# Will this change to a Trainium2 kernel pass its check?

The kernel runs 4 model parts in a row (deberta, vae, musicgen, opt350) on the 8 cores of one Trainium2 chip. It is written with Tile and Bass and kept as a source tree under src/, which a build step joins into one file. The check builds it, runs it in the instruction-level simulator with the race detector on, and compares the outputs with a reference. The source before the change passes.

## The change

~~~diff
--- a/src/common/arena.py
+++ b/src/common/arena.py
@@ -36,7 +36,11 @@
 def plan(bufs, stages):
     at = {s: i for i, s in enumerate(stages)}
     size, span = (lambda b: b.bytes() * b.copies), (lambda b: at[b.last] - at[b.first])
-    keys = [lambda b: (-size(b), at[b.first]), lambda b: (-span(b), -size(b)), lambda b: -size(b) * (1 + span(b)), lambda b: (at[b.first], -size(b))]
+    keys = [
+        lambda b: (-size(b), at[b.first]), lambda b: (-size(b), -at[b.last]), lambda b: (-size(b), -span(b)),
+        lambda b: (-span(b), -size(b)), lambda b: -size(b) * (1 + span(b)), lambda b: -size(b) * (4 + span(b)),
+        lambda b: (at[b.first], -size(b)), lambda b: (-at[b.last], -size(b)),
+    ]
     top, offsets = min((_first_fit(sorted(bufs, key=k), at) for k in keys), key=lambda r: r[0])
     assert top <= LIMIT, f"SBUF plan needs {top} bytes of {LIMIT}"
     for b in bufs:
--- a/src/deberta/attention.py
+++ b/src/deberta/attention.py
@@ -1,6 +1,6 @@
 from src.common.events import Events
 from src.common.kit import ACT, ALU, BF16, F32
-from src.deberta import biases
+from src.deberta import biases, jobs
 from src.deberta.config import KB, S
 CHUNKS = ((0, 512), (512, 512), (1024, 256))
 UNITS = [(h, m) for m in range(5) for h in (0, 1)] + [(2, m) for m in range(5)]
@@ -8,13 +8,15 @@
 PAIRS = [tuple(range(u, min(u + 2, N))) for u in range(0, N, 2)]
 LARGEST = 3.4028234663852886e38
 SPLIT = 2
-KINDS = ("s", "cm", "exp", "rc", "nrm", "t0", "t1", "e0", "e1", "pv", "oev")
+KINDS = ("job", "jev", "s", "cm", "exp", "rc", "nrm", "t0", "t1", "e0", "e1", "pv", "oev")
 def puts(pair):
     return 1 if UNITS[pair[0]][0] == 0 else len(pair)
 class Pipeline:
     def __init__(self, kit):
         self.kit, self.ev = kit, Events(kit, "da", KINDS)
-        self.score = [kit.bank("d.score", [128, S], i=i) for i in range(2)]
+        both = [kit.bank("d.score", [128, 3 * 512], i=i) for i in range(2)]
+        self.score, self.jobs = [t[:, 0:S] for t in both], jobs.Jobs(kit, self.ev, both[1])
+        self.psum = both
         self.low = kit.bank("d.low", [128, 512])
         self.high = kit.bank("d.high", [128, KB - SPLIT, 128], BF16)
         self.neg = [kit.sb("d_neg", copy=i) for i in range(2)]
@@ -24,13 +26,16 @@
         self.send = kit.state["d_send"]
         self.t0 = self.low[:].bitcast(BF16)[:, 0 : 128 * SPLIT].rearrange("p (b c) -> p b c", c=128)
         self.o = self.low[:, 256:384]
+    def slot(self, u):
+        return self.score[u % 2 if u > jobs.SINGLE else 0]
     def scores(self, u):
         kit, ev, (h, m) = self.kit, self.ev, UNITS[u]
         QT, swapped, KTt, T = (kit.state[n] for n in ("d_QT", "d_QT2", "d_KT", "d_T"))
-        ps, queries, t = self.score[u % 2], slice(128 * m, 128 * m + 128), h // 2
+        ps, queries, t = self.slot(u), slice(128 * m, 128 * m + 128), h // 2
         near = slice(64 * (h % 2), 64 * (h % 2) + 64)
         far = slice(64 - near.start, 128 - near.start)
-        ev.wait(kit.nc.tensor, "cm", u - 1)
+        ev.wait(kit.nc.tensor, "cm", u - 1 if u > jobs.SINGLE + 1 else u)
+        ev.wait(kit.nc.tensor, "jev", jobs.ALL if u > jobs.SINGLE else 0)
         for c, (c0, n) in enumerate(CHUNKS):
             rows = far if c == 1 else near
             q = swapped[rows, queries] if c == 1 and h < 2 else QT[rows, t, queries]
@@ -53,6 +58,7 @@
         kit, ev, pair = self.kit, self.ev, PAIRS[p]
         for kind, n in (("e0", pair[-1] + 1), ("e1", pair[-1] + 1), ("oev", sum(map(puts, PAIRS[:p])))):
             ev.wait(kit.nc.tensor, kind, n)
+        ev.wait(kit.nc.tensor, "jev", jobs.VALUES)
         for b in range(KB):
             for side, u in enumerate(pair):
                 h = UNITS[u][0]
@@ -63,7 +69,7 @@
         ev.mark("pv", last)
     def keep_warm(self, n):
         for _ in range(n):
-            self.kit.nc.tensor.matmul(self.score[0][:, 0:512], self.kit.ones[:], self.kit.filler[:], start=True, stop=True)
+            self.kit.nc.tensor.matmul(self.psum[0][:, 0:512], self.kit.ones[:], self.kit.filler[:], start=True, stop=True)
     def divide(self, u):
         v, ev, st, prob = self.kit.nc.vector, self.ev, self.st[u % 4], self.prob[u % 3]
         ev.wait(v, "exp", u + 1)
@@ -74,7 +80,7 @@
         v, ev = self.kit.nc.vector, self.ev
         ev.wait(v, "s", u + 1)
         low = self.st[u % 4][:, 0:1]
-        ev.mark("cm", v.tensor_scalar(self.neg[u % 2][:], self.score[u % 2][:], -1.0, LARGEST, ALU.mult, ALU.min, accum_out=low))
+        ev.mark("cm", v.tensor_scalar(self.neg[u % 2][:], self.slot(u), -1.0, LARGEST, ALU.mult, ALU.min, accum_out=low))
     def move_low(self, u):
         v, ev = self.kit.nc.vector, self.ev
         ev.wait(v, "t0", u + 1)
@@ -109,20 +115,24 @@
             p = ending.get(k - 3)
             if p is not None:
                 self.mix(p)
-            for f, u in ((self.turn, k - 2), (self.scores, k + 1)):
-                at(u) and f(u)
+            at(k - 2) and self.turn(k - 2)
+            for job in jobs.PLAN.get(k, ()):
+                self.jobs.multiply(job)
+            at(k + 1) and self.scores(k + 1)
             for f, u in ((self.divide, k - 2), (self.move_scores, k), (self.move_low, k - 2)):
                 at(u) and f(u)
             if p is not None:
                 self.put(p)
-            for f, u in ((self.exp, k - 1), (self.move_high, k - 2)):
-                at(u) and f(u)
+            at(k - 1) and self.exp(k - 1)
+            for job in jobs.PLAN.get(k, ()):
+                self.jobs.move(job)
+            at(k - 2) and self.move_high(k - 2)
         self.keep_warm(12)
     def tiles(self):
         st = self.kit.state
         inputs = [st[n] for n in ("d_QT", "d_QT2", "d_KT", "d_T", "d_V", "d_early")] + [self.kit.anti, self.kit.ident, self.kit.ones, self.kit.filler]
-        own = [*self.score, self.low, self.high, *self.neg, *self.prob, *self.turned, *self.st, self.send]
-        return {"oev": inputs + own}
+        own = [*self.psum, self.low, self.high, *self.neg, *self.prob, *self.turned, *self.st, self.send]
+        return {"jev": self.jobs.tensors(), "oev": inputs + own}
 def run(kit):
     kit.state["d_send"] = kit.sb("d_send")
     kit.nc.vector.memset(kit.state["d_send"][64:128, :, 1, :], 0.0)
--- a/src/deberta/biases.py
+++ b/src/deberta/biases.py
@@ -16,7 +16,8 @@
         for side, h in enumerate(heads):
             at = H * "qkv".index(name) + h
             (nc.scalar.copy if c % 2 else nc.vector.tensor_copy)(out[E * side : E * side + E, c : c + 1], ps[:, at : at + 1])
+    nc.vector.tensor_scalar_mul(out[:, len(COLUMNS) :], column(kit, "q2"), 0.125)
 def column(kit, key):
-    c = list(COLUMNS).index(key)
+    c = [*COLUMNS, "q2 scaled"].index(key)
     return kit.state["d_early"][:, c : c + 1]
 
--- /dev/null
+++ b/src/deberta/jobs.py
@@ -0,0 +1,50 @@
+from src.common.kit import ACT
+from src.deberta import biases
+from src.deberta.config import KB, KT
+PLAN = {0: [("v", b) for b in range(0, 4)], 1: [("v", b) for b in range(4, 7)], 2: [("v", b) for b in range(7, KB)],
+        3: [("q", 0), ("q", 1)], 4: [("k", 0)], 5: [("k", 1)]}
+ORDER = [job for step in sorted(PLAN) for job in PLAN[step]]
+VALUES, ALL = KB, len(ORDER)
+SINGLE = 6
+class Jobs:
+    def __init__(self, kit, ev, banks):
+        self.kit, self.ev, self.banks, st = kit, ev, banks, kit.state
+        self.xT, self.xTq, self.wk, self.wv, self.wq22 = (st[n] for n in ("d_xT", "d_xTq", "d_wk", "d_wv", "d_wq22"))
+        self.QT, self.KT, self.V = st["d_QT"], st["d_KT"], st["d_V"]
+    def tensors(self):
+        return [self.xT, self.xTq, self.wk, self.wv, self.wq22]
+    def bank(self, j, n):
+        at = 512 * (j % 3)
+        return self.banks[:, at : at + n]
+    def multiply(self, job):
+        pe, j, (kind, i) = self.kit.nc.tensor, ORDER.index(job), job
+        self.ev.wait(pe, "jev", j - 2)
+        for k in range(KT):
+            ends = dict(start=k == 0, stop=k == KT - 1)
+            if kind == "v":
+                last = pe.matmul(self.bank(j, 192), self.xT[:, k, 128 * i : 128 * i + 128], self.wv[:, k, :], **ends)
+            elif kind == "q":
+                c0, n = ((0, 128), (128, 512))[i]
+                last = pe.matmul(self.bank(j, n), self.wq22[:, k, :], self.xTq[:, k, c0 : c0 + n], **ends)
+            else:
+                for side, (c0, n) in enumerate(((0, 512), (512, 512)) if i == 0 else ((1024, 256),)):
+                    out = self.bank(j, n)[64 * side : 64 * side + 64, :]
+                    last = pe.matmul(out, self.wk[:, k, 128:192], self.xT[:, k, c0 : c0 + n], **ends)
+        self.ev.mark("job", last)
+    def move(self, job):
+        act, j, (kind, i) = self.kit.nc.scalar, ORDER.index(job), job
+        self.ev.wait(act, "job", j + 1)
+        column = lambda key: biases.column(self.kit, key)
+        if kind == "v":
+            last = act.copy(self.V[:, i, :], self.bank(j, 192))
+        elif kind == "q":
+            c0, n = ((0, 128), (128, 512))[i]
+            last = act.activation(self.QT[:, 1, c0 : c0 + n], self.bank(j, n), ACT.Identity, bias=column("q2 scaled"), scale=0.125)
+        elif i == 0:
+            for side in range(2):
+                rows = slice(64 * side, 64 * side + 64)
+                last = act.add(self.KT[rows, 1, 512 * side : 512 * side + 512], self.bank(j, 512)[rows, :], column("k2")[rows, :])
+        else:
+            last = act.add(self.KT[0:64, 1, 1024:1280], self.bank(j, 256)[0:64, :], column("k2")[0:64, :])
+        self.ev.mark("jev", last)
+
--- a/src/deberta/layer.py
+++ b/src/deberta/layer.py
@@ -4,8 +4,9 @@
     load.run(kit)
     qkv.run(kit)
 def run(kit, each):
+    attention.run(kit)
     kit.stream.issue("o_K")
-    attention.run(kit)
+    qkv.own_rows_T(kit)
     VECS.turn(kit, "d.ln")
     kit.stream.issue("o_V", gate=ffn.project(kit))
     ffn.run(kit, each)
--- a/src/deberta/plan.py
+++ b/src/deberta/plan.py
@@ -7,7 +7,7 @@
     whole("up", "deberta_b_up", FT), whole("g_m", "deberta_g_m", KT), whole("b_m", "deberta_b_m", KT),
 ])
 BANKS = {
-    "d.xT": (0, 1, 6), "d.heads": (7,), "d.k": (2, 3), "d.q": (7, 0), "d.v": (4, 5),
+    "d.xT": (0, 1, 6), "d.heads": (7,), "d.xo": (2, 3), "d.k": (2, 3), "d.q": (7, 0),
     "d.score": (0, 3), "d.low": (6,), "d.high": (7,),
     "d.wo": (0, 3), "d.ln": (6, 7), "d.down": (0, 1), "d.up": (2, 3, 4, 5),
     "d.rows": (5, 6),
@@ -15,26 +15,26 @@
 def bufs():
     return VECS.bufs() + [
         Buf("d_heads", (64,), BF16, "d_load", "d_qkv"),
-        Buf("d_early", (7,), F32, "d_load", "d_attn"),
+        Buf("d_early", (8,), F32, "d_load", "d_attn"),
         Buf("d_xn", (D,), BF16, "d_load", "d_qkv", copies=KB),
-        Buf("d_xT", (KT, S), BF16, "d_load", "d_qkv"),
-        Buf("d_xTq", (KT, S // 2), BF16, "d_load", "d_qkv"),
+        Buf("d_xT", (KT, S), BF16, "d_load", "d_jobs"),
+        Buf("d_xTq", (KT, S // 2), BF16, "d_load", "d_jobs"),
         Buf("d_wq", (KT, 192), BF16, "d_load", "d_qkv"),
-        Buf("d_wk", (KT, 192), BF16, "d_load", "d_qkv"),
-        Buf("d_w2", (KT, 128), BF16, "d_load", "d_qkv", copies=2),
+        Buf("d_wk", (KT, 192), BF16, "d_load", "d_jobs"),
+        Buf("d_w2", (KT, 128), BF16, "d_load", "d_jobs", copies=2),
         Buf("d_QT2", (640,), BF16, "d_qkv", "d_attn"),
-        Buf("d_wv", (KT, 192), BF16, "d_load", "d_qkv"),
+        Buf("d_wv", (KT, 192), BF16, "d_load", "d_jobs"),
         Buf("d_T", (H, T_COLS), BF16, "d_load", "d_attn"),
-        Buf("d_xo", (2, D), BF16, "d_load", "d_attn"),
+        Buf("d_xo", (2, D), BF16, "d_load", "d_mix"),
         Buf("d_xoT", (KT, COLS), BF16, "d_load", "d_mix"),
         Buf("d_QT", (2, 640), BF16, "d_qkv", "d_attn"),
         Buf("d_KT", (2, S), BF16, "d_qkv", "d_attn"),
         Buf("d_V", (KB, 192), BF16, "d_qkv", "d_attn"),
-        Buf("d_P", (S,), BF16, "d_attn", "d_attn", copies=3),
-        Buf("d_neg", (S,), F32, "d_attn", "d_attn", copies=2),
-        Buf("d_PT", (KB, 128), BF16, "d_attn", "d_attn", copies=4),
-        Buf("d_st", (4,), F32, "d_attn", "d_attn", copies=4),
-        Buf("d_send", (8, 2, 80), BF16, "d_attn", "d_mix"),
+        Buf("d_P", (S,), BF16, "d_jobs", "d_attn", copies=3),
+        Buf("d_neg", (S,), F32, "d_jobs", "d_attn", copies=2),
+        Buf("d_PT", (KB, 128), BF16, "d_jobs", "d_attn", copies=4),
+        Buf("d_st", (4,), F32, "d_jobs", "d_attn", copies=4),
+        Buf("d_send", (8, 2, 80), BF16, "d_jobs", "d_mix"),
         Buf("d_recv", (8, 2, 80), BF16, "d_load", "d_mix"),
         Buf("d_wo", (4, 2, D), BF16, "d_load", "d_mix"),
         Buf("d_bo", (D,), BF16, "d_load", "d_mix"),
--- a/src/deberta/qkv.py
+++ b/src/deberta/qkv.py
@@ -7,9 +7,10 @@
 class Projections:
     def __init__(self, kit):
         self.kit, self.nc, st = kit, kit.nc, kit.state
-        self.wq, self.wk, self.wv = st["d_wq"], st["d_wk"], st["d_wv"]
-        self.xT, self.xTq, self.QT, self.QT2, self.KT, self.V = (kit.sb("d_" + n) for n in ("xT", "xTq", "QT", "QT2", "KT", "V"))
-        st.update(d_QT=self.QT, d_QT2=self.QT2, d_KT=self.KT, d_V=self.V)
+        self.wq, self.wk = st["d_wq"], st["d_wk"]
+        names = ("xT", "xTq", "QT", "QT2", "KT", "V")
+        st.update({"d_" + n: kit.sb("d_" + n) for n in names})
+        self.xT, self.xTq, self.QT, self.QT2, self.KT, _ = (st["d_" + n] for n in names)
         self.turns = 0
     def pairs_of_heads(self, which):
         if which == "k":
@@ -17,7 +18,7 @@
             self.wk10 = out
         else:
             w, out, sources = self.wq, self.kit.sb("d_w2", copy=1), (128, 128)
-            self.wq22 = out
+            self.kit.state["d_wq22"] = out
         for at, src in zip((0, 64), sources):
             self.nc.vector.tensor_copy(out[:, :, at : at + 64], w[:, :, src : src + 64])
     def turn(self, blocks):
@@ -35,38 +36,19 @@
         ps = self.kit.bank("d.k", [128, n], i=i)
         accumulate(self.nc, ps[:], ((w[:, k, 0:128], self.xT[:, k, c0 : c0 + n]) for k in range(KT)))
         self.nc.scalar.add(self.KT[:, 0, c0 : c0 + n], ps[:], biases.column(self.kit, bias))
-    def keys_third(self):
-        w = self.wk[:, :, 128:192]
-        ps = [self.kit.bank("d.k", [128, 512], i=i) for i in range(2)]
-        for k in range(KT):
-            for i in range(2):
-                out = ps[i][64 * i : 64 * i + 64, :]
-                self.nc.tensor.matmul(out, w[:, k, :], self.xT[:, k, 512 * i : 512 * i + 512], start=k == 0, stop=k == KT - 1)
-        bias = biases.column(self.kit, "k2")
-        for i in range(2):
-            rows = slice(64 * i, 64 * i + 64)
-            self.nc.scalar.add(self.KT[rows, 1, 512 * i : 512 * i + 512], ps[i][rows, :], bias[rows, :])
-        ps = self.kit.bank("d.k", [128, 256])
-        accumulate(self.nc, ps[0:64, :], ((w[:, k, :], self.xT[:, k, 1024:1280]) for k in range(KT)))
-        self.nc.scalar.add(self.KT[0:64, 1, 1024:1280], ps[0:64, :], bias[0:64, :])
-    def queries(self, t, w, bias):
+    def queries(self, w, bias):
         for i, (c0, n) in enumerate(((0, 128), (128, 512))):
             ps = self.kit.bank("d.q", [128, n], i=i)
             accumulate(self.nc, ps[:], ((w[:, k, 0:128], self.xTq[:, k, c0 : c0 + n]) for k in range(KT)))
-            self.nc.vector.tensor_scalar(self.QT[:, t, c0 : c0 + n], ps[:], biases.column(self.kit, bias), 0.125, ALU.add, ALU.mult)
+            self.nc.vector.tensor_scalar(self.QT[:, 0, c0 : c0 + n], ps[:], biases.column(self.kit, bias), 0.125, ALU.add, ALU.mult)
     def swap(self):
         for to, src in ((0, 64), (64, 0)):
             self.nc.vector.tensor_copy(self.QT2[to : to + 64, :], self.QT[src : src + 64, 0, :])
-    def values(self, blocks):
-        for b in blocks:
-            ps = self.kit.bank("d.v", [128, 192], i=b % 2)
-            accumulate(self.nc, ps[:], ((self.xT[:, k, 128 * b : 128 * b + 128], self.wv[:, k, :]) for k in range(KT)))
-            (self.nc.scalar.copy if b % 2 else self.nc.vector.tensor_copy)(self.V[:, b, :], ps[:])
 def own_rows_T(kit):
     nc, xo = kit.nc, kit.state["d_xo"]
     xoT = kit.state["d_xoT"] = kit.sb("d_xoT")
     for hf in range(2):
-        ps = kit.bank("d.v", [128, KT, 80], BF16, hf)
+        ps = kit.bank("d.xo", [128, KT, 80], BF16, hf)
         for k in range(KT):
             nc.tensor.transpose(ps[:, k, :], xo[0:80, hf, 128 * k : 128 * k + 128], kit.ident[0:80, 0:80])
         nc.vector.tensor_copy(xoT[:, :, 80 * hf : 80 * hf + 80], ps[:])
@@ -83,11 +65,7 @@
         p.keys(512, 512, p.wk10, "k10", 1)
         p.turn(range(8, KB))
         p.keys(1024, 256, p.wk, "k01", 0)
-        p.queries(0, p.wq, "q01")
+        p.queries(p.wq, "q01")
         p.swap()
         p.pairs_of_heads("q")
-        p.values(range(KB))
-        p.queries(1, p.wq22, "q2")
-        own_rows_T(kit)
-        p.keys_third()
 
--- a/src/schedule.py
+++ b/src/schedule.py
@@ -5,7 +5,7 @@
 from src.opt350 import attention as o_attention, config as o_config, ffn as o_ffn, load as o_load, plan as o_plan
 from src.vae import config as v_config, conv as v_conv, layer as v_layer, load as v_load, plan as v_plan
 STAGES = [
-    "d_load", "d_qkv", "d_attn", "d_mix", "d_ffn", "d_out", "v_c1", "v_c2", "v_qkv", "v_attn", "v_out",
+    "d_load", "d_qkv", "d_jobs", "d_attn", "d_mix", "d_ffn", "d_out", "v_c1", "v_c2", "v_qkv", "v_attn", "v_out",
     "m_self", "m_cross", "m_ffn", "o_qkv", "o_attn", "end",
 ]
 MEETINGS = [
~~~

## Review

The diff moves work of src/deberta/qkv.py into the attention pipeline and adds a stage d_jobs. First lines 1-80 of src/deberta/attention.py are read: which engine waits on which count, and in what order do the steps issue scores, turns and mixes?

~~~text
$ cat -n src/deberta/attention.py | sed -n '1,80p'
1	from src.common.events import Events
2	from src.common.kit import ACT, ALU, BF16, F32
3	from src.deberta import biases
4	from src.deberta.config import KB, S
5	CHUNKS = ((0, 512), (512, 512), (1024, 256))
6	UNITS = [(h, m) for m in range(5) for h in (0, 1)] + [(2, m) for m in range(5)]
7	N = len(UNITS)
8	PAIRS = [tuple(range(u, min(u + 2, N))) for u in range(0, N, 2)]
9	LARGEST = 3.4028234663852886e38
10	SPLIT = 2
11	KINDS = ("s", "cm", "exp", "rc", "nrm", "t0", "t1", "e0", "e1", "pv", "oev")
12	def puts(pair):
13	    return 1 if UNITS[pair[0]][0] == 0 else len(pair)
14	class Pipeline:
15	    def __init__(self, kit):
16	        self.kit, self.ev = kit, Events(kit, "da", KINDS)
17	        self.score = [kit.bank("d.score", [128, S], i=i) for i in range(2)]
18	        self.low = kit.bank("d.low", [128, 512])
19	        self.high = kit.bank("d.high", [128, KB - SPLIT, 128], BF16)
20	        self.neg = [kit.sb("d_neg", copy=i) for i in range(2)]
21	        self.prob = [kit.sb("d_P", copy=i) for i in range(3)]
22	        self.turned = [kit.sb("d_PT", copy=i) for i in range(4)]
23	        self.st = [kit.sb("d_st", copy=i) for i in range(4)]
24	        self.send = kit.state["d_send"]
25	        self.t0 = self.low[:].bitcast(BF16)[:, 0 : 128 * SPLIT].rearrange("p (b c) -> p b c", c=128)
26	        self.o = self.low[:, 256:384]
27	    def scores(self, u):
28	        kit, ev, (h, m) = self.kit, self.ev, UNITS[u]
29	        QT, swapped, KTt, T = (kit.state[n] for n in ("d_QT", "d_QT2", "d_KT", "d_T"))
30	        ps, queries, t = self.score[u % 2], slice(128 * m, 128 * m + 128), h // 2
31	        near = slice(64 * (h % 2), 64 * (h % 2) + 64)
32	        far = slice(64 - near.start, 128 - near.start)
33	        ev.wait(kit.nc.tensor, "cm", u - 1)
34	        for c, (c0, n) in enumerate(CHUNKS):
35	            rows = far if c == 1 else near
36	            q = swapped[rows, queries] if c == 1 and h < 2 else QT[rows, t, queries]
37	            kit.nc.tensor.matmul(ps[:, c0 : c0 + n], q, KTt[rows, t, c0 : c0 + n], start=True, stop=False)
38	        j = 1024 - 256 * m
39	        for c0, n in CHUNKS:
40	            last = kit.nc.tensor.matmul(ps[:, c0 : c0 + n], kit.anti[:], T[:, h, j + c0 : j + c0 + n], start=False, stop=True)
41	        ev.mark("s", last)
42	    def turn(self, u):
43	        kit, ev = self.kit, self.ev
44	        put = sum(puts(pair) for pair in PAIRS if pair[-1] <= u - 2)
45	        for kind, n in (("nrm", u + 1), ("e0", u), ("e1", u), ("oev", put)):
46	            ev.wait(kit.nc.tensor, kind, n)
47	        for b in range(KB):
48	            out = self.t0[:, b] if b < SPLIT else self.high[:, b - SPLIT]
49	            last = kit.nc.tensor.transpose(out, self.prob[u % 3][:, 128 * b : 128 * b + 128], kit.ident[:])
50	            if b in (SPLIT - 1, KB - 1):
51	                ev.mark("t0" if b < SPLIT else "t1", last)
52	    def mix(self, p):
53	        kit, ev, pair = self.kit, self.ev, PAIRS[p]
54	        for kind, n in (("e0", pair[-1] + 1), ("e1", pair[-1] + 1), ("oev", sum(map(puts, PAIRS[:p])))):
55	            ev.wait(kit.nc.tensor, kind, n)
56	        for b in range(KB):
57	            for side, u in enumerate(pair):
58	                h = UNITS[u][0]
59	                last = kit.nc.tensor.matmul(
60	                    self.o[64 * side : 64 * side + 64], kit.state["d_V"][:, b, 64 * h : 64 * h + 64], self.turned[u % 4][:, b, :],
61	                    start=b == 0, stop=b == KB - 1,
62	                )
63	        ev.mark("pv", last)
64	    def keep_warm(self, n):
65	        for _ in range(n):
66	            self.kit.nc.tensor.matmul(self.score[0][:, 0:512], self.kit.ones[:], self.kit.filler[:], start=True, stop=True)
67	    def divide(self, u):
68	        v, ev, st, prob = self.kit.nc.vector, self.ev, self.st[u % 4], self.prob[u % 3]
69	        ev.wait(v, "exp", u + 1)
70	        ev.mark("rc", v.reciprocal(st[:, 2:3], st[:, 1:2]))
71	        ev.wait(v, "rc", u + 1)
72	        ev.mark("nrm", v.tensor_scalar_mul(prob[:], prob[:], st[:, 2:3]))
73	    def move_scores(self, u):
74	        v, ev = self.kit.nc.vector, self.ev
75	        ev.wait(v, "s", u + 1)
76	        low = self.st[u % 4][:, 0:1]
77	        ev.mark("cm", v.tensor_scalar(self.neg[u % 2][:], self.score[u % 2][:], -1.0, LARGEST, ALU.mult, ALU.min, accum_out=low))
78	    def move_low(self, u):
79	        v, ev = self.kit.nc.vector, self.ev
80	        ev.wait(v, "t0", u + 1)
~~~

Those lines show scores at line 33 waits for cm of u-1 and mix reads d_V at line 60; the step loop was not in the lines shown. This look asks for the rest of the file: how are loop steps ordered, and what does Events receive through tiles()?

~~~text
$ cat -n src/deberta/attention.py | sed -n '81,150p'
81	        ev.mark("e0", v.tensor_copy(self.turned[u % 4][:, 0:SPLIT, :], self.t0))
82	    def put(self, p):
83	        v, ev, pair = self.kit.nc.vector, self.ev, PAIRS[p]
84	        ev.wait(v, "pv", p + 1)
85	        both = puts(pair) == 1 and len(pair) == 2
86	        for side, u in enumerate(pair[:1] if both else pair):
87	            h, m = UNITS[u]
88	            rows = slice(0, 128) if both else slice(64 * side, 64 * side + 64)
89	            to = rows if both else slice(0, 64)
90	            bias = biases.column(self.kit, "v01" if both else "v2")
91	            if m == 0:
92	                out, n = self.send[to, :, h // 2, 64:80], 16
93	            else:
94	                out, n = self.send[to, 2 * m - 2 : 2 * m, h // 2, 0:64], 64
95	            ev.mark("oev", v.tensor_scalar_add(out, self.o[rows].rearrange("p (s c) -> p s c", c=n), bias[rows, :]))
96	    def exp(self, u):
97	        a, ev, st = self.kit.nc.scalar, self.ev, self.st[u % 4]
98	        ev.wait(a, "cm", u + 1)
99	        ev.mark("exp", a.activation(self.prob[u % 3][:], self.neg[u % 2][:], ACT.Exp, bias=st[:, 0:1], scale=-1.0, accum_out=st[:, 1:2]))
100	    def move_high(self, u):
101	        a, ev = self.kit.nc.scalar, self.ev
102	        ev.wait(a, "t1", u + 1)
103	        ev.mark("e1", a.copy(self.turned[u % 4][:, SPLIT:, :], self.high[:]))
104	    def run(self):
105	        at = lambda u: 0 <= u < N
106	        ending = {pair[-1]: p for p, pair in enumerate(PAIRS)}
107	        self.scores(0)
108	        for k in range(N + 3):
109	            p = ending.get(k - 3)
110	            if p is not None:
111	                self.mix(p)
112	            for f, u in ((self.turn, k - 2), (self.scores, k + 1)):
113	                at(u) and f(u)
114	            for f, u in ((self.divide, k - 2), (self.move_scores, k), (self.move_low, k - 2)):
115	                at(u) and f(u)
116	            if p is not None:
117	                self.put(p)
118	            for f, u in ((self.exp, k - 1), (self.move_high, k - 2)):
119	                at(u) and f(u)
120	        self.keep_warm(12)
121	    def tiles(self):
122	        st = self.kit.state
123	        inputs = [st[n] for n in ("d_QT", "d_QT2", "d_KT", "d_T", "d_V", "d_early")] + [self.kit.anti, self.kit.ident, self.kit.ones, self.kit.filler]
124	        own = [*self.score, self.low, self.high, *self.neg, *self.prob, *self.turned, *self.st, self.send]
125	        return {"oev": inputs + own}
126	def run(kit):
127	    kit.state["d_send"] = kit.sb("d_send")
128	    kit.nc.vector.memset(kit.state["d_send"][64:128, :, 1, :], 0.0)
129	    p, done = Pipeline(kit), {}
130	    with kit.tc.tile_critical(name="d_attention", done=done):
131	        p.run()
132	        p.ev.close(done, p.tiles())
133	    (kit.state["d_recv"],) = kit.post.scatter("d_mix", (p.send[:], "R p S t c -> S p R t c"))
~~~

The diff creates Events with two more kinds, job and jev, imported from src/common/events.py at line 1 of the attention file. How are marks and waits implemented, are counts cumulative per kind, and what does a wait on an old count do?

~~~text
$ cat -n src/common/events.py | sed -n '1,80p'
1	class Events:
2	    def __init__(self, kit, prefix, kinds):
3	        self.sems = {k: kit.tc.alloc_semaphore(f"{prefix}_{k}") for k in kinds}
4	        self.count = dict.fromkeys(kinds, 0)
5	    def mark(self, kind, inst):
6	        inst.then_inc(self.sems[kind], 1)
7	        self.count[kind] += 1
8	        return inst
9	    def wait(self, engine, kind, n):
10	        if n > 0:
11	            engine.wait_ge(self.sems[kind], n)
12	    def close(self, done, tiles):
13	        for kind, sem in self.sems.items():
14	            done[(sem, self.count[kind])] = list(tiles.get(kind, ()))
~~~

The diff adds a stage to STAGES in src/schedule.py, and buffers in the plans are placed by stage. Which stage names do the meetings and streams of src/schedule.py use, and does any refer to deberta stages by position?

~~~text
$ cat -n src/schedule.py | sed -n '1,80p'
1	from src.common import arena, consts, norms, order, stream
2	from src.common.exchange import Land, Post
3	from src.deberta import config as d_config, layer as d_layer, load as d_load, output as d_output, plan as d_plan
4	from src.musicgen import config as m_config, ffn as m_ffn, layer as m_layer, load as m_load, plan as m_plan
5	from src.opt350 import attention as o_attention, config as o_config, ffn as o_ffn, load as o_load, plan as o_plan
6	from src.vae import config as v_config, conv as v_conv, layer as v_layer, load as v_load, plan as v_plan
7	STAGES = [
8	    "d_load", "d_qkv", "d_attn", "d_mix", "d_ffn", "d_out", "v_c1", "v_c2", "v_qkv", "v_attn", "v_out",
9	    "m_self", "m_cross", "m_ffn", "o_qkv", "o_attn", "end",
10	]
11	MEETINGS = [
12	    ("d_mix", [Land("d_recv")]),
13	    *((f"v_gn{i}", [Land("v_all", i, (8, 4, 4))]) for i in (0, 1)),
14	    ("v_gn2", [Land("v_all", 2, (8, 4, 2)), Land("v_xs")]),
15	    ("y0", ()),
16	    ("m_odd", [Land("m_odd", rows=64)]),
17	    ("m_mix0", [Land("m_mixes", 0)]),
18	    ("m_mix1", [Land("m_mixes", 1)]),
19	    ("y1", ()),
20	    ("m_rows", [Land("m_rows")]),
21	    ("m_part", [Land("m_parts")]),
22	    ("o_mix", [Land("o_mixes")]),
23	    ("m_sum", [Land("m_y2")]),
24	    ("o_part", [Land("o_parts")]),
25	]
26	def shard_spec():
27	    return {**d_config.SHARDS, **v_config.SHARDS, **m_config.SHARDS, **o_config.SHARDS}
28	def run(kit):
29	    bufs = consts.bufs(STAGES[0], STAGES[-1]) + d_plan.bufs() + v_plan.bufs() + m_plan.bufs() + o_plan.bufs()
30	    table = arena.plan(bufs, STAGES)
31	    banks = {**d_plan.BANKS, **v_plan.BANKS, **m_plan.BANKS, **o_plan.BANKS}
32	    sb_pool, ps_pool = arena.pools(kit.tc)
33	    with sb_pool as sb, ps_pool as ps:
34	        kit.arena = arena.Arena(kit.tc, sb, ps, table, banks)
35	        consts.build(kit)
36	        norms.table(kit)
37	        loads = d_load.LOADS + v_load.EARLY + o_load.EARLY + v_load.LOADS + m_load.LOADS + o_load.VECTORS + o_load.LATER + o_load.FIRST + m_load.LATE + o_load.LATE
38	        kit.stream = stream.Stream(kit, loads)
39	        d_layer.start(kit)
40	        constants(kit)
41	        with order.by_hand(kit):
42	            kit.post = Post(kit, MEETINGS)
43	            d_layer.run(kit, lambda k: v_conv.take(kit, k))
44	            v_plan.VECS.turn(kit, "v.vecs")
45	            v_layer.run(kit, lambda: while_second_norm(kit), [("o_bv", "v_gn0"), ("o_wo", "v_gn1")])
46	            d_output.send(kit, kit.marks["v_s"])
47	            m_layer.hand_over(kit, lambda: m_load.memory(kit))
48	            fills = [while_self_gathers, after_self, while_cross_gathers, after_cross]
49	            m_layer.run(kit, [lambda f=f: f(kit) for f in fills])
50	            o_attention.take_rows(kit)
51	            d_output.store(kit, kit.marks["o_in"])
52	            o_attention.run(kit, lambda: m_ffn.finish(kit))
53	            v_layer.store(kit, kit.marks["o_mix"])
54	            o_ffn.run(kit)
55	def constants(kit):
56	    v_load.constants(kit)
57	    m_load.constants(kit)
58	    o_load.constants(kit)
59	def while_second_norm(kit):
60	    d_output.rows(kit)
61	    m_plan.VECS.turn(kit, "m.vecs")
62	def while_self_gathers(kit):
63	    kit.stream.issue("m_wco", gate=kit.marks["m_in"])
64	    o_load.turn_keys(kit)
65	def after_self(kit):
66	    kit.stream.issue("o_down", gate=kit.marks["m_mix0"])
67	def while_cross_gathers(kit):
68	    o_plan.VECS.turn(kit, "o.vecs")
69	def after_cross(kit):
70	    v_layer.send(kit, kit.marks["m_mix1"])
~~~

The diff changes plan() in src/common/arena.py and lengthens the life of d_xo and others. How does first fit decide that two buffers may overlap, and what orders the reuse of bytes at run time?

~~~text
$ cat -n src/common/arena.py | sed -n '1,80p'
1	from dataclasses import dataclass
2	from concourse import mybir
3	import concourse.bass as bass
4	from src.common.kit import P
5	LIMIT = 207 * 1024
6	ALIGN = 64
7	BANK = 2048
8	@dataclass
9	class Buf:
10	    name: str
11	    shape: tuple
12	    dtype: object
13	    first: str
14	    last: str
15	    copies: int = 1
16	    offset: int = -1
17	    def bytes(self):
18	        n = mybir.dt.size(self.dtype)
19	        for d in self.shape:
20	            n *= d
21	        return -(-n // ALIGN) * ALIGN
22	def _first_fit(bufs, at):
23	    placed, offsets = [], {}
24	    for b in bufs:
25	        lo, hi, need = at[b.first], at[b.last], b.bytes() * b.copies
26	        assert lo <= hi, b.name
27	        busy = sorted((offsets[o.name], offsets[o.name] + o.bytes() * o.copies) for o in placed if at[o.first] <= hi and at[o.last] >= lo)
28	        off = 0
29	        for s, e in busy:
30	            if off + need <= s:
31	                break
32	            off = max(off, e)
33	        offsets[b.name] = off
34	        placed.append(b)
35	    return max(offsets[b.name] + b.bytes() * b.copies for b in bufs), offsets
36	def plan(bufs, stages):
37	    at = {s: i for i, s in enumerate(stages)}
38	    size, span = (lambda b: b.bytes() * b.copies), (lambda b: at[b.last] - at[b.first])
39	    keys = [lambda b: (-size(b), at[b.first]), lambda b: (-span(b), -size(b)), lambda b: -size(b) * (1 + span(b)), lambda b: (at[b.first], -size(b))]
40	    top, offsets = min((_first_fit(sorted(bufs, key=k), at) for k in keys), key=lambda r: r[0])
41	    assert top <= LIMIT, f"SBUF plan needs {top} bytes of {LIMIT}"
42	    for b in bufs:
43	        b.offset = offsets[b.name]
44	    return {b.name: b for b in bufs}
45	class Arena:
46	    def __init__(self, tc, sb_pool, ps_pool, table, banks):
47	        self.tc, self.sb_pool, self.ps_pool, self.table, self.banks = tc, sb_pool, ps_pool, table, banks
48	        self.count = 0
49	    def sb(self, name, copy=0, shape=None, dtype=None):
50	        b = self.table[name]
51	        assert copy < b.copies
52	        self.count += 1
53	        return self.sb_pool.tile(
54	            [P, *(shape or b.shape)], dtype or b.dtype, name=f"{name}_{self.count}", offset=b.offset + copy * b.bytes()
55	        )
56	    def bank(self, key, i, shape, dtype):
57	        self.count += 1
58	        return self.ps_pool.tile(list(shape), dtype, name=f"{key}_{self.count}", offset=self.banks[key][i] * BANK)
59	def pools(tc):
60	    return (
61	        tc.tile_pool(name="sb", bufs=1),
62	        tc.tile_pool(name="ps", bufs=1, space=bass.MemoryType.PSUM),
63	    )
~~~

The schedule and arena lines show first fit keeps buffers apart only where their stage ranges overlap, and Events.close lists tiles per final count. Which buffers of src/ begin at d_attn, and so may now lie over the projection inputs that stay live in d_jobs? The names d_attn, d_qkv and d_load come from STAGES.

~~~text
$ grep -rnE '"d_(attn|qkv|jobs|mix)"|stream\.issue|\.issue\(|gate=' src
src/opt350/plan.py:22:        Buf("o_K", (B, 128), BF16, "d_attn", "m_cross"),
src/opt350/plan.py:23:        Buf("o_V", (B, 128), BF16, "d_attn", "o_attn"),
src/deberta/layer.py:7:    kit.stream.issue("o_K")
src/deberta/layer.py:10:    kit.stream.issue("o_V", gate=ffn.project(kit))
src/deberta/plan.py:17:        Buf("d_heads", (64,), BF16, "d_load", "d_qkv"),
src/deberta/plan.py:18:        Buf("d_early", (7,), F32, "d_load", "d_attn"),
src/deberta/plan.py:19:        Buf("d_xn", (D,), BF16, "d_load", "d_qkv", copies=KB),
src/deberta/plan.py:20:        Buf("d_xT", (KT, S), BF16, "d_load", "d_qkv"),
src/deberta/plan.py:21:        Buf("d_xTq", (KT, S // 2), BF16, "d_load", "d_qkv"),
src/deberta/plan.py:22:        Buf("d_wq", (KT, 192), BF16, "d_load", "d_qkv"),
src/deberta/plan.py:23:        Buf("d_wk", (KT, 192), BF16, "d_load", "d_qkv"),
src/deberta/plan.py:24:        Buf("d_w2", (KT, 128), BF16, "d_load", "d_qkv", copies=2),
src/deberta/plan.py:25:        Buf("d_QT2", (640,), BF16, "d_qkv", "d_attn"),
src/deberta/plan.py:26:        Buf("d_wv", (KT, 192), BF16, "d_load", "d_qkv"),
src/deberta/plan.py:27:        Buf("d_T", (H, T_COLS), BF16, "d_load", "d_attn"),
src/deberta/plan.py:28:        Buf("d_xo", (2, D), BF16, "d_load", "d_attn"),
src/deberta/plan.py:29:        Buf("d_xoT", (KT, COLS), BF16, "d_load", "d_mix"),
src/deberta/plan.py:30:        Buf("d_QT", (2, 640), BF16, "d_qkv", "d_attn"),
src/deberta/plan.py:31:        Buf("d_KT", (2, S), BF16, "d_qkv", "d_attn"),
src/deberta/plan.py:32:        Buf("d_V", (KB, 192), BF16, "d_qkv", "d_attn"),
src/deberta/plan.py:33:        Buf("d_P", (S,), BF16, "d_attn", "d_attn", copies=3),
src/deberta/plan.py:34:        Buf("d_neg", (S,), F32, "d_attn", "d_attn", copies=2),
src/deberta/plan.py:35:        Buf("d_PT", (KB, 128), BF16, "d_attn", "d_attn", copies=4),
src/deberta/plan.py:36:        Buf("d_st", (4,), F32, "d_attn", "d_attn", copies=4),
src/deberta/plan.py:37:        Buf("d_send", (8, 2, 80), BF16, "d_attn", "d_mix"),
src/deberta/plan.py:38:        Buf("d_recv", (8, 2, 80), BF16, "d_load", "d_mix"),
src/deberta/plan.py:39:        Buf("d_wo", (4, 2, D), BF16, "d_load", "d_mix"),
src/deberta/plan.py:40:        Buf("d_bo", (D,), BF16, "d_load", "d_mix"),
src/deberta/plan.py:44:        Buf("d_v", (KT, COLS), F32, "d_mix", "d_out"),
src/deberta/plan.py:45:        Buf("d_vb", (KT, COLS), BF16, "d_mix", "d_out"),
src/deberta/plan.py:46:        Buf("d_sq", (KT, COLS), BF16, "d_mix", "d_out"),
src/deberta/plan.py:47:        Buf("d_mean", (COLS,), F32, "d_mix", "d_out"),
src/deberta/plan.py:48:        Buf("d_rstd", (COLS,), F32, "d_mix", "d_out"),
src/deberta/plan.py:49:        Buf("d_x1", (COLS,), BF16, "d_mix", "d_out", copies=KT),
src/deberta/attention.py:133:    (kit.state["d_recv"],) = kit.post.scatter("d_mix", (p.send[:], "R p S t c -> S p R t c"))
src/deberta/load.py:40:    kit.stream.issue("d_wk")
src/deberta/load.py:42:    kit.stream.issue("d_wv")
src/deberta/load.py:45:    kit.stream.issue("d_vecs_rows")
src/musicgen/attention.py:46:    nc.vector.tensor_reduce(st[:, 0:2], scores, AX.X, ALU.max, negate=True)
src/vae/layer.py:4:    loads = [lambda l=l, g=g: kit.stream.issue(l, gate=kit.marks[g]) for l, g in loads]
(49 lines in all)
~~~

The lines of src/schedule.py construct Stream(kit, loads) from a fixed order and issue some loads by name. This look reads src/common/stream.py whole through a match on each line: which loads are issued at once, on which queue, and where does each tile get allocated?

~~~text
$ grep -rnE . src/common/stream.py
1:from src.common import order
2:class Load:
3:    def __init__(self, buf, parts):
4:        self.buf, self.parts = buf, parts
5:def tiles(buf, name, k=None):
6:    def parts(ins):
7:        src = ins[name][:, :].rearrange("(k p) n -> p k n", p=128)
8:        step = k or src.shape[1]
9:        return [((slice(None), slice(a, a + step)), src[:, a : a + step]) for a in range(0, src.shape[1], step)]
10:    return Load(buf, parts)
11:def row(buf, name):
12:    return Load(buf, lambda ins: [((slice(0, 1), slice(None)), ins[name][:].rearrange("(a c) -> a c", a=1))])
13:def vectors(pack):
14:    return Load(pack.name + "_rows", pack.parts)
15:RING = 12
16:class Stream:
17:    def __init__(self, kit, loads):
18:        self.kit, self.todo, self.last = kit, list(loads), None
19:        self.sems, self.count = [kit.tc.alloc_semaphore(f"stream{i}") for i in range(RING)], 0
20:    def issue(self, upto, gate=None):
21:        n = [l.buf for l in self.todo].index(upto) + 1
22:        for load in self.todo[:n]:
23:            self._load(load, gate)
24:            gate = None
25:        self.todo = self.todo[n:]
26:    def _load(self, load, gate):
27:        kit = self.kit
28:        t = kit.state[load.buf] = kit.sb(load.buf)
29:        sem, done = self.sems[self.count % RING], {}
30:        self.count += 1
31:        with kit.tc.tile_critical(name="load_" + load.buf, done=done) as section:
32:            parts = load.parts(kit.ins)
33:            for at, src in parts:
34:                kit.nc.sync.dma_start(out=t[at], in_=src).then_inc(sem, 16)
35:            done[(sem, 16 * len(parts))] = [t]
36:        order.after(kit, section, gate, "stream gate")
37:        self.put(section)
38:    def put(self, dma):
39:        order.behind(self.kit, dma, self.last, "stream order")
40:        self.last = dma
~~~

Stream.issue, lines 20-25, loads every todo entry up to the named one, allocating tiles at once and in order. This look asks for the stage ranges of the vae and opt350 buffers and the load lists in front of o_K, over the plans and load files of src/.

~~~text
$ grep -rnE 'Buf\("[vo]_[^)]*\).*"(d_[a-z0-9]*|v_c1|v_c2|v_qkv)"|^(LOADS|EARLY|LATER|FIRST|VECTORS)|tiles\("[vod]_|row\("[vod]_|Load\("[vod]_|vectors\(|Pack\(|Vectors\(' src
src/opt350/plan.py:5:VECS = Pack("o_vecs", "d_ffn", "end", [whole(k, "opt350_b_" + k, 1) for k in ("q", "k")] + [whole("b_up", "opt350_b_up", FT)] + [
src/opt350/plan.py:15:        *(Buf("o_w" + n, (KT, 128), BF16, "v_c1", "o_qkv") for n in ("q", "k", "v")),
src/opt350/plan.py:16:        Buf("o_wo", (KT, D), BF16, "v_c1", "o_attn"),
src/opt350/plan.py:19:        Buf("o_bv", (128,), BF16, "v_c1", "o_qkv"),
src/opt350/plan.py:20:        Buf("o_bo", (D,), BF16, "v_c1", "o_attn"),
src/opt350/plan.py:21:        Buf("o_bdown", (D,), BF16, "v_c1", "end"),
src/opt350/plan.py:22:        Buf("o_K", (B, 128), BF16, "d_attn", "m_cross"),
src/opt350/plan.py:23:        Buf("o_V", (B, 128), BF16, "d_attn", "o_attn"),
src/opt350/plan.py:25:        Buf("o_Q", (B, 64), BF16, "d_load", "o_attn"),
src/opt350/plan.py:26:        Buf("o_vs", (128,), BF16, "d_load", "o_attn"),
src/opt350/plan.py:27:        Buf("o_diag", (B, 2), BF16, "d_load", "o_attn"),
src/opt350/load.py:13:VECTORS = [vectors(VECS)]
src/opt350/load.py:14:EARLY, LATER = [Load("o_K", cache_parts("opt350_k_past"))], [Load("o_V", cache_parts("opt350_v_past"))]
src/opt350/load.py:15:FIRST = [tiles("o_w" + n, "opt350_w_" + n) for n in ("q", "k", "v")] + [row("o_bo", "opt350_b_o"), row("o_bdown", "opt350_b_down"), row("o_bv", "opt350_b_v"), tiles("o_wo", "opt350_w_o", 4)]
src/opt350/load.py:16:LATE = [tiles("o_up", "opt350_w_up"), tiles("o_down", "opt350_w_down")]
src/deberta/plan.py:5:VECS = Pack("d_vecs", "d_load", "d_out", [
src/deberta/load.py:34:FIRST = [Load("d_w" + n, narrow("deberta_w_" + n)) for n in ("k", "q", "v")]
src/deberta/load.py:35:LOADS = FIRST + [Load("d_wo", wo_parts), row("d_bo", "deberta_b_o"), tiles("d_up", "deberta_w_up", 1)]
src/deberta/load.py:36:LOADS += [tiles("d_down", "deberta_w_down", 6), row("d_bdown", "deberta_b_down"), vectors(VECS)]
src/musicgen/plan.py:5:VECS = Pack("m_vecs", "d_ffn", "m_ffn", [whole(k, "musicgen_" + k, KT) for k in ("g_a", "b_a", "g_c", "b_c", "g_m", "b_m")])
src/musicgen/load.py:7:LOADS = [Load("m_mem", lambda ins: [((slice(None),), ins["musicgen_mem"][:, :])])]
src/musicgen/load.py:8:LOADS += [tiles("m_w" + n, "musicgen_w_" + n) for n in ("q", "k", "v", "ck", "cv", "cq")]
src/musicgen/load.py:9:LOADS += [vectors(VECS), tiles("m_wo", "musicgen_w_o", 4), tiles("m_up", "musicgen_w_up"), tiles("m_down", "musicgen_w_down")]
src/vae/plan.py:5:VECS = Pack("v_vecs", "d_ffn", "v_out", [whole(k, "vae_" + k, KT) for k in (
src/vae/plan.py:16:        Buf("v_c1", (3, *sq), BF16, "d_attn", "v_c1"),
src/vae/plan.py:17:        Buf("v_c2", (3, *sq), BF16, "d_attn", "v_c2"),
src/vae/plan.py:22:        Buf("v_bo", (C,), BF16, "d_ffn", "v_out"),
src/vae/plan.py:23:        Buf("v_mask", (18,), F32, "d_load", "v_c2"),
src/vae/plan.py:24:        Buf("v_group", (128,), F32, "d_load", "v_qkv"),
src/vae/plan.py:25:        Buf("v_mhalf", (KT,), F32, "d_load", "v_qkv"),
src/vae/plan.py:26:        Buf("v_zero", (1,), F32, "d_load", "v_qkv"),
src/vae/plan.py:27:        Buf("v_ex", (KT, 4), F32, "v_c1", "v_qkv", copies=3),
src/vae/plan.py:28:        Buf("v_all", (8, KT, 4), F32, "d_mix", "v_qkv", copies=3),
src/vae/plan.py:29:        Buf("v_gn", (136,), F32, "v_c1", "v_out", copies=3),
src/vae/plan.py:30:        Buf("v_stat", (KT, 6), F32, "d_out", "v_qkv", copies=3),
src/vae/plan.py:31:        Buf("v_ends", (2, KT), F32, "v_c1", "v_c2"),
src/vae/plan.py:32:        Buf("v_wide", (KT, 130), BF16, "v_c1", "v_c2", copies=2),
src/vae/plan.py:33:        Buf("v_x2", (KT, 128), F32, "v_c2", "v_out"),
src/vae/plan.py:34:        Buf("v_x2n", (C,), F32, "v_c2", "v_out"),
src/vae/plan.py:35:        Buf("v_h", (KT, 128), BF16, "v_qkv", "v_qkv"),
(48 lines in all)
~~~

The grep showed o_K as the one entry of o_load.EARLY, and v_c1, v_c2, o_K and o_V from d_attn; all may reuse bytes released at d_jobs. v_all starts at d_mix and is a landing per MEETINGS. When are landing tiles claimed, and on which engine does a scatter stand relative to d_xo's later read?

~~~text
$ cat -n src/common/exchange.py | sed -n '1,80p'
1	from dataclasses import dataclass
2	from concourse import mybir
3	from concourse.replica_groups import get_cc_xor_peer_info
4	from src.common import order
5	from src.common.kit import CORES
6	GROUP = [list(range(CORES))]
7	NODE = 128
8	def _route(core, xor):
9	    to = get_cc_xor_peer_info(core, xor)
10	    return dict(pid=to.peer_pid, routing_id=to.peer_routing_id, dma_engine_mask=to.peer_dma_mask)
11	def _engines(core, xor):
12	    return _route(core ^ xor, xor)["dma_engine_mask"].bit_count()
13	@dataclass
14	class Land:
15	    buf: str
16	    copy: int = 0
17	    shape: tuple = None
18	    rows: int = 128
19	class Post:
20	    def __init__(self, kit, meetings):
21	        self.kit, self.todo, self.now = kit, list(meetings), None
22	        self.open()
23	    def open(self):
24	        if not self.todo or not self.todo[0][1]:
25	            return
26	        name, lands = self.todo.pop(0)
27	        tiles = [self.kit.sb(l.buf, copy=l.copy, shape=l.shape) for l in lands]
28	        aps = [t[0 : l.rows] for t, l in zip(tiles, lands)]
29	        guard = self.kit.tc.collective(replica_groups=GROUP, shared_outs=aps, sems=len(aps))
30	        self.now = name, tiles, aps, guard, guard.__enter__()
31	    def gather(self, name, *parts):
32	        return self._send(name, "repeat", parts)
33	    def scatter(self, name, *parts):
34	        return self._send(name, "rearrange", parts)
35	    def _send(self, name, how, parts):
36	        now, tiles, aps, guard, cc = self.now
37	        assert now == name, (now, name)
38	        incs = [
39	            cc.remote_dma_broadcast_einops(dst, src, remote_sem=sem, **{how: pattern})
40	            for sem, dst, (src, pattern) in zip(cc.sems, aps, parts)
41	        ]
42	        for sem, inc, dst in zip(cc.sems, incs, aps):
43	            cc.wait_inc(sem, inc, acquire=[dst])
44	        guard.__exit__(None, None, None)
45	        self.open()
46	        return tiles
47	    def to_root(self, name, land, sends, gate):
48	        assert self.todo.pop(0) == (name, ())
49	        with self.kit.tc.collective(replica_groups=GROUP, shared_outs=land, sems=1, stream=name) as cc:
50	            (sem,) = cc.sems
51	            for arm in self.kit.tc.SwitchCoreId([mybir.EngineType.Pool], n=NODE):
52	                rank = arm.logical % CORES
53	                if rank:
54	                    for dst, src in sends(rank):
55	                        dma = cc.remote_dma(dst, src, remote_sem=sem, **_route(arm.logical, rank))
56	                        order.after(self.kit, dma, gate, "send to rank 0 late")
57	                else:
58	                    cc.wait_entry_barrier(synchronizes=[])
59	                    cc.wait_inc(sem, sum(_engines(arm.logical, r) * len(sends(r)) for r in range(1, CORES)), acquire=land)
60	        self.open()
61	def at_root(kit, stores, gate):
62	    for arm in kit.tc.SwitchCoreId([mybir.EngineType.SP], n=NODE):
63	        if arm.logical % CORES == 0:
64	            for out, src in stores:
65	                order.after(kit, kit.nc.sync.dma_start(out=out, in_=src), gate, "store late")
~~~

Stream.put and Stream._load call order.behind and order.after, and src/schedule.py line 41 opens order.by_hand around d_layer.run. Does this keep program order on each engine, so that the o_K loads moved behind the attention section cannot stand ahead of it?

~~~text
$ cat -n src/common/order.py | sed -n '1,70p'
1	from contextlib import contextmanager
2	from concourse import mybir
3	def _ins(x):
4	    return x if isinstance(x, mybir.Instruction) else x.ins
5	def _dep(kit, later, earlier, kind, why):
6	    info = mybir.DependencyInfo(kind, mybir.DependencyReason.DATA)
7	    kit.tc.add_manual_dep(_ins(later), _ins(earlier).name, info, reason=why)
8	def after(kit, later, earlier, why="hand order"):
9	    if earlier is not None:
10	        _dep(kit, later, earlier, mybir.DependencyClass.Sync, why)
11	def behind(kit, later, earlier, why="hand order"):
12	    if earlier is not None and not kit.by_hand:
13	        _dep(kit, later, earlier, mybir.DependencyClass.NoSync, why)
14	@contextmanager
15	def by_hand(kit, *engines):
16	    e = mybir.EngineType
17	    names = {"pe": e.PE, "dve": e.DVE, "act": e.Activation, "pool": e.Pool, "sp": e.SP}
18	    with kit.tc.manual_schedule(engines={names[n] for n in engines or names}):
19	        kit.by_hand = True
20	        yield
21	        kit.by_hand = False
~~~

The diff writes column len(COLUMNS) of d_early, widened from 7 to 8, from column q2. Which keys does COLUMNS hold, and is d_early in kit.state before the added call to column?

~~~text
$ cat -n src/deberta/biases.py | sed -n '1,25p'
1	from src.common.kit import BF16
2	from src.deberta.config import E, H
3	COLUMNS = {
4	    "q01": ("q", 0, 1), "q2": ("q", 2, 2), "k01": ("k", 0, 1), "k10": ("k", 1, 0), "k2": ("k", 2, 2), "v01": ("v", 0, 1), "v2": ("v", 2, 2),
5	}
6	def load(kit, engine):
7	    rows = kit.state["d_heads"] = kit.sb("d_heads")
8	    for i, n in enumerate("qkv"):
9	        engine.dma_start(out=rows[H * i : H * i + H, :], in_=kit.ins["deberta_b_" + n][:].rearrange("(h e) -> h e", e=E))
10	def turn(kit):
11	    nc, n = kit.nc, 3 * H
12	    ps = kit.bank("d.heads", [E, n], BF16)
13	    nc.tensor.transpose(ps[:], kit.state["d_heads"][0:n, :], kit.ident[0:n, 0:n])
14	    out = kit.state["d_early"] = kit.sb("d_early")
15	    for c, (name, *heads) in enumerate(COLUMNS.values()):
16	        for side, h in enumerate(heads):
17	            at = H * "qkv".index(name) + h
18	            (nc.scalar.copy if c % 2 else nc.vector.tensor_copy)(out[E * side : E * side + E, c : c + 1], ps[:, at : at + 1])
19	def column(kit, key):
20	    c = list(COLUMNS).index(key)
21	    return kit.state["d_early"][:, c : c + 1]
~~~

COLUMNS has seven keys and d_early is stored at line 14, so column 7 is valid. Post.open claims v_all right after the d_mix scatter, and order.py keeps issue order by hand. Jobs.move marks one of two ACT adds for job k 0: do the docs say completions on one engine are in order, so one mark covers both?

~~~text
$ grep -rnE 'in.order|program order|complet.*order|earlier (write|instruction)|same engine|own engine|pipelin|race detect' docs
(library or docs, not printed)
~~~

Whether one mark covers both adds stays open. Byte total of the SBUF plan and the number of semaphores available also stay open. Counts, bank reuse and stage ranges were worked through. What does the check give?

## Verdict

1. The change moves the values, head-2 queries and head-2 keys into the attention section, on PE and ACT, and loads up to o_K behind it.
2. Banks: job j uses bank j mod 3 and waits for jev j-2, which covers job j-3. Score slot 1 shares those banks; its first unit, 7, waits for all 14 jobs.
3. Single slot: units 1 to 6 wait for cm u, unit 7 also. Unit 8 waits for cm 7, the move of unit 6 from slot 0.
4. Waits: ACT reaches job moves of step k after exp(k-1), whose cm comes from move_scores in step k-1. PE needs jev from moves that do not wait on its later work. No cycle.
5. Readers: mix waits for 10 values; head 2 begins at unit 10, behind jev 14. Scale and bias agree: 0.125x plus 0.125b.
6. SBUF: the job inputs live to d_jobs and attention's tiles start there, so they stay apart. v_c1, v_c2, o_K and o_V start at d_attn; their loads are claimed after the section, which releases the inputs at final jev.
7. The v_all landing starts at d_mix and opens after the scatter; d_xo, now read later, lives through d_mix, so they do not share bytes.
8. Open: the plan's byte total, the semaphore supply, and one mark for two ACT adds, likely covered by in-order completion. These are judged harmless.

Forecast: passes.

## The check

~~~text
tile_stack_deberta_vae_musicgen_opt350.py: 42 modules, 1798 lines
Relative error of output 0 in the simulator: 3.256e-03
Relative error of output 1 in the simulator: 4.112e-03
Relative error of output 2 in the simulator: 4.833e-03
Relative error of output 3 in the simulator: 1.130e-02
1 passed
~~~

## What the pass rests on

The check passed with errors of 3.256e-03, 4.112e-03, 4.833e-03 and 1.130e-02, so the three points left open did no harm in this run. The chosen guard is the jev wait in Jobs.multiply, which protects the three PSUM banks that 14 jobs share. Does the kernel fail when this wait alone is taken away?

In src/deberta/jobs.py, job j writes bank j mod 3, and the wait for jev j-2 holds PE until ACT has moved job j-3 out of that bank. Step 0 issues jobs 0 to 3 in a row, with no other PE wait between them. Without the line, job 3 may write block 3 of V into the bank from which ACT copies block 0. The race detector should name a race between that PE write and the ACT read.

~~~diff
--- a/src/deberta/jobs.py
+++ b/src/deberta/jobs.py
@@ -18,7 +18,6 @@
         return self.banks[:, at : at + n]
     def multiply(self, job):
         pe, j, (kind, i) = self.kit.nc.tensor, ORDER.index(job), job
-        self.ev.wait(pe, "jev", j - 2)
         for k in range(KT):
             ends = dict(start=k == 0, stop=k == KT - 1)
             if kind == "v":
~~~

The build goes through, and the run stops with a RaceCondition on the second d.score PSUM tile, between a PE matmul of job 3 and the ACT copy of job 0.

~~~text
tile_stack_deberta_vae_musicgen_opt350.py: 42 modules, 1797 lines
E   concourse.bass_interp.WorkerRaceCondition: Worker process crashed during simulation: 1 (exit code 1), 2 (exit code 1), 3 (exit code 1), 4 (exit code 1), 5 (exit code 1), 6 (exit code 1), 7 (exit code 1), 8 (exit code 1)
E   Worker 1 raised bass_rust.PsumBankConflict: PSUM bank conflict (core 0): PE WRITE(d.score_68_448) and the earlier Activation READ(d.score_68_448) both use PSUM bank 3, partitions 0-31, and nothing orders them: the earlier instruction is Activation instruction #18 and engine PE is only synchronized with Activation instructions through #17. Two engines may not access one 2048-byte PSUM bank within the same 32-partition quadrant at the same time, reads included and whether or not their bytes overlap (here partitions 0-127 on Activation and 0-127 on PE): the bank is one single-ported RAM per partition and the hardware does not arbitrate. On trn2 the NEFF runs to completion and NRT reports TRAINIUM_NC_ERROR_TYPE_PSUM_COLLISION (NRT_EXEC_COMPLETED_WITH_ERR, code 1004), a colliding read can return corrupted data and a colliding Activation or DVE write is mostly dropped; measured for every pairing of a PE write, an Activation read or write and a DVE read or write in one block, clean across quadrants and across banks. Order the two with a semaphore wait, or put them on different banks. (n
E   Prior Instruction I-506 : ACT TensorCopy wait:S[da_job]>=1 out=[dt.bfloat16@d_V_34_224_set:[[1920, 128], [1, 192]]] in=[dt.float32@d.score_68_448_set:[[1536, 128], [1, 192]]]  update:S[da_jev]++1 layer=timed_kernel
E   Current Instruction I-490 :  PE Matmult out=[dt.float32@d.score_68_448_set:[[1536, 128], [1, 192]]] in=[dt.bfloat16@d_wv_20_157_set:[[1152, 128], [1, 192]], dt.bfloat16@d_xT_29_219_set+384:[[7680, 128], [1, 128]]] start_tensor_calc=True stop_tensor_calc=False tile_size=(128, 128) tile_position=(0, 0)  layer=timed_kernel
E   Prior READ AP: PhysicalAccessPattern(ap=[[1536, 128], [1, 192]], offset=0, dtype=dt.float32, dynamic_ap_info=None, memref='d.score_68_448', memsetref='d.score_68_448_set', shape_register=None, bass_ap=None)
E   Current WRITE AP: PhysicalAccessPattern(ap=[[1536, 128], [1, 192]], offset=0, dtype=dt.float32, dynamic_ap_info=None, memref='d.score_68_448', memsetref='d.score_68_448_set', shape_register=None, bass_ap=None)
E   Prior Instruction Traceback:
E     File "test_sim_stack_deberta_vae_musicgen_opt350.py", line 1161, in test_tile_stack_deberta_vae_musicgen_opt350
E       _rtest()
E     File "test_sim_stack_deberta_vae_musicgen_opt350.py", line 867, in test_tile_stack_deberta_vae_musicgen_opt350
E       _ret = tile_stack_deberta_vae_musicgen_opt350_kernel(tc, ins, outs)
E     File "src/main.py:6, in tile_stack_deberta_vae_musicgen_opt350_kernel
E       schedule__run(common_kit__Kit(tc, ins, outs))
E     File "src/schedule.py:43, in schedule__run
E       deberta_layer__run(kit, lambda k: vae_conv__take(kit, k))
E     File "src/deberta/layer.py:7, in deberta_layer__run
E       deberta_attention__run(kit)
E     File "src/deberta/attention.py:141, in deberta_attention__run
E       p.run()
E     File "src/deberta/attention.py:128, in run
E       self.jobs.move(job)
E     File "src/deberta/jobs.py:38, in move
E       last = act.copy(self.V[:, i, :], self.bank(j, 192))
E   Current Instruction Traceback:
E     File "test_sim_stack_deberta_vae_musicgen_opt350.py", line 1161, in test_tile_stack_deberta_vae_musicgen_opt350
E       _rtest()
E     File "test_sim_stack_deberta_vae_musicgen_opt350.py", line 867, in test_tile_stack_deberta_vae_musicgen_opt350
E       _ret = tile_stack_deberta_vae_musicgen_opt350_kernel(tc, ins, outs)
E     File "src/main.py:6, in tile_stack_deberta_vae_musicgen_opt350_kernel
E       schedule__run(common_kit__Kit(tc, ins, outs))
E     File "src/schedule.py:43, in schedule__run
E       deberta_layer__run(kit, lambda k: vae_conv__take(kit, k))
E     File "src/deberta/layer.py:7, in deberta_layer__run
E       deberta_attention__run(kit)
E     File "src/deberta/attention.py:141, in deberta_attention__run
E       p.run()
E     File "src/deberta/attention.py:120, in run
E       self.jobs.multiply(job)
E     File "src/deberta/jobs.py:24, in multiply
E       last = pe.matmul(self.bank(j, 192), self.xT[:, k, 128 * i : 128 * i + 128], self.wv[:, k, :], **ends)
E   (The other workers' errors are in this exception's `raised`, and on stderr.)
1 failed
~~~

## Why

In src/deberta/jobs.py, job j writes bank j mod 3 of the second d.score tile. From job 3 on, PE first waits for jev j-2, the count that ACT's move of job j-3 reaches. The changed kernel passed. With this wait alone removed, the run failed on PSUM bank 3: PE's matmul for block 3 of the values was unordered with ACT's copy of block 0. The runs do not isolate the other waits, the SBUF stage ranges or the later o_K loads.

To carry away: the version whose jobs reused banks without the jev wait failed.

Read before the verdict: src/deberta/attention.py:1-80, src/deberta/attention.py:81-150, src/common/events.py:1-80, src/schedule.py:1-80, src/common/arena.py:1-80, src/common/exchange.py:1-80, src/common/order.py:1-70, src/deberta/biases.py:1-25.
